# Will this change to a Trainium2 kernel pass its check?

The kernel runs 3 model parts in a row (retnet, hunyuan, clip) on the 8 cores of one Trainium2 chip. It is written with Tile and Bass and kept as a source tree under src/, which a build step joins into one file. The check builds it, runs it in the instruction-level simulator with the race detector on, and compares the outputs with a reference. The source before the change passes.

## The change

~~~diff
--- a/src/hunyuan/layer.py
+++ b/src/hunyuan/layer.py
@@ -77,11 +77,12 @@
     exchanged_tiles(L)
 def project(L):
     L.heads_block = open_block(L, [L.m2, L.xown, L.Kall, L.Vall, *L.mixg], "mod2 xown keys values mix0 mix1")
-    for tt in range(NT):
-        L.before.store(tt)
     L.wm2, plan_m2 = plan_wmod(L, "w_mod2", 22 * 128, 11 * 128)
     L.wo, plan_o = plan_square(L, "w_o", rows="(p t) n -> p t n")
-    L.stream.prefetch("text", [plan_m2, plan_text(L), plan_late_vectors(L) + plan_o])
+    L.stream.prefetch("text", [plan_m2, plan_text(L), plan_late_vectors(L)])
+    for tt in range(4, NT):
+        L.before.store(tt)
+    L.stream.prefetch("w_o", [plan_o])
     text_tiles(L)
     run(L, ORDER_QKV, STEPS)
 def attention(L):
--- a/src/retnet/layer.py
+++ b/src/retnet/layer.py
@@ -52,6 +52,9 @@
     L.y = L.take("own_rows", "y", [P, NB, CW], BF)
     L.handover = Handover(L, "handover.first", NB, CW)
     L.handover.open([f"rows{b}" for b in range(NB)] + names, also)
+def store_rows(L, blocks):
+    for b in blocks:
+        L.handover.store(b)
 def hold_bulk(L):
     L.stream.hold(L.recv.values())
 def settle(L):
--- a/src/schedule.py
+++ b/src/schedule.py
@@ -16,6 +16,7 @@
     modulation_tiles(H)
     retnet.open_handover(R, ["mod01"], [H.m01])
     hunyuan.take_rows(H, R.handover, R.y)
+    retnet.store_rows(R, range(4))
     layers = {"r": (R, retnet.STEPS), "h": (H, hunyuan.STEPS)}
     weave(BETWEEN, layers)
     hunyuan.projection_tiles(H)
~~~

## Review

The change moves the stores of row blocks 0 to 3 into src/schedule.py and blocks 4 and up behind a stream prefetch in src/hunyuan/layer.py. What does the order of calls in src/schedule.py look like around the new store_rows call?

~~~text
$ cat -n src/schedule.py | sed -n '1,70p'
1	from src.clip import layer as clip
2	from src.common.order import weave
3	from src.hunyuan import layer as hunyuan
4	from src.hunyuan.plan import modulation_tiles
5	from src.retnet import layer as retnet
6	BETWEEN = """
7	h:begin0 r:U2 h:zero0 r:D1 h:vec0 r:t2 r:S0 r:U3 h:cond0 h:zero1 r:D2 r:t3 r:S1 h:zero2 r:U4 h:mod0
8	h:stats0 r:D3 h:apply0 r:t4 r:S2 h:stats1 r:U5 h:tables0 h:finish0 r:D4 h:apply1 r:t5 r:S3 h:stats2 r:D5
9	"""
10	LAST_ROWS = "h:turn0 r:S4 h:bias0 h:qkv0 h:apply2 r:S5 h:norm0 h:stats3 h:apply3"
11	def first_layer(R, H):
12	    retnet.start(R)
13	    retnet.attention(R)
14	    retnet.feed_forward(R)
15	    hunyuan.first_weights(H)
16	    modulation_tiles(H)
17	    retnet.open_handover(R, ["mod01"], [H.m01])
18	    hunyuan.take_rows(H, R.handover, R.y)
19	    layers = {"r": (R, retnet.STEPS), "h": (H, hunyuan.STEPS)}
20	    weave(BETWEEN, layers)
21	    hunyuan.projection_tiles(H)
22	    weave(LAST_ROWS, layers)
23	    retnet.hold_bulk(R)
24	def second_layer(R, H, C):
25	    hunyuan.project(H)
26	    retnet.settle(R)
27	    hunyuan.attention(H)
28	    hunyuan.output(H)
29	    hunyuan.cross(H)
30	    hunyuan.second_norm(H)
31	    clip.prefetch(C)
32	    hunyuan.up(H)
33	    clip.prepare(C)
34	def third_layer(H, C):
35	    clip.both_layers(C, hunyuan.down(H), H.handover)
~~~

The stores go through a class called Handover. Where in src is Handover defined, and which lines use its store, open or rows?

~~~text
$ grep -rnE '[Hh]andover|before\.|\.store\(' src
src/retnet/layer.py:2:from src.common.handover import Handover
src/retnet/layer.py:51:def open_handover(L, names, also):
src/retnet/layer.py:53:    L.handover = Handover(L, "handover.first", NB, CW)
src/retnet/layer.py:54:    L.handover.open([f"rows{b}" for b in range(NB)] + names, also)
src/retnet/layer.py:58:    L.handover.all_sent()
src/retnet/ffn.py:58:    L.handover.send(b, y, slice(0, CW), f"rows{b}")
src/hunyuan/layer.py:2:from src.common.handover import Handover
src/hunyuan/layer.py:58:    "mod": lambda L, _: modulate(L, L.wm01, [slice(t, D, KT) for t in range(KT)], L.before.block, L.m01, "mod01"),
src/hunyuan/layer.py:72:def take_rows(L, handover, y):
src/hunyuan/layer.py:73:    L.x, L.y, L.before = [handover.rows(tt, D) for tt in range(NT)], y, handover
src/hunyuan/layer.py:81:        L.before.store(tt)
src/hunyuan/layer.py:124:    L.handover = Handover(L, "handover.second", NT, SL)
src/hunyuan/layer.py:125:    L.down_block = L.handover.open([f"{n}{tt}" for n in ("recv", "rows") for tt in range(NT)], also=L.recv)
src/hunyuan/layer.py:135:    L.handover.all_sent()
src/hunyuan/ffn.py:81:    L.handover.send(tt, o[:], slice(0, SL), f"rows{tt}")
src/schedule.py:17:    retnet.open_handover(R, ["mod01"], [H.m01])
src/schedule.py:18:    hunyuan.take_rows(H, R.handover, R.y)
src/schedule.py:35:    clip.both_layers(C, hunyuan.down(H), H.handover)
src/common/handover.py:5:class Handover:
src/common/handover.py:26:            self.store(b)
src/common/memory.py:22:188256  24576  handover.first        retnet.down       hunyuan.qkv
src/common/memory.py:23:113632  16896  handover.second       hunyuan.down      clip.start
src/clip/layer.py:67:def both_layers(L, before, handover):
src/clip/layer.py:68:    L.rows = handover.rows
src/clip/layer.py:70:    first = [("before", before), ("stores", handover.stores()), ("rows", normalise_rows(L)), ("open", open_up(L))]
~~~

The grep placed Handover in src/common/handover.py. The new call at src/schedule.py comes before weave(BETWEEN), while src/retnet/ffn.py:58 sends the rows in a step. What does store issue, on which queue, and what makes it wait for the rows?

~~~text
$ cat -n src/common/handover.py | sed -n '1,60p'
1	from src.common.exchange import open_block
2	from src.common.names import BF, CORES, P
3	from src.common.planner import Cost
4	from src.common.tiles import rows
5	class Handover:
6	    def __init__(self, L, area, tiles, cols):
7	        self.L, self.sources = L, []
8	        self.landed = [L.take(area, f"rows{b}", [P, CORES, cols], BF) for b in range(tiles)]
9	    def open(self, names, also=()):
10	        self.block = open_block(self.L, [*also, *self.landed], [*names, "sent"])
11	        return self.block
12	    def send(self, b, src, cols, name):
13	        self.block.share(self.landed[b][:, :, cols], src, name, sent="sent")
14	        self.sources.append(src)
15	    def all_sent(self):
16	        self.block.all_sent("sent", len(self.sources), self.sources)
17	    def rows(self, b, n):
18	        return rows(self.landed[b][:])[:, 0:n]
19	    def store(self, b):
20	        sp = self.L.nc.sync
21	        out = self.L.out[b * P:(b + 1) * P, :].rearrange("t (c d) -> t c d", c=CORES)
22	        sp.dma_start(out=out, in_=self.landed[b][:], cond=self.L.m.index(sp) == 0)
23	    def stores(self):
24	        for b, _ in enumerate(self.landed):
25	            yield Cost(("dma", 0.1), needs=[("landed", b)])
26	            self.store(b)
~~~

The retnet layer holds open_handover, settle and hold_bulk beside the new store_rows. How does src/retnet/layer.py open the block and settle?

~~~text
$ cat -n src/retnet/layer.py | sed -n '1,64p'
1	from src.common.exchange import open_block
2	from src.common.handover import Handover
3	from src.common.names import BF, P
4	from src.common.order import chain, run
5	from src.retnet.config import CW, EARLY, NB, ORDER_ATTN, ORDER_FFN, ORDER_LAST_MIX
6	from src.retnet.ffn import (
7	    down_part, finish, gelu, out_proj, residual, second_rms, send_x1, turn_hid, up_proj,
8	)
9	from src.retnet.loads import load_weights
10	from src.retnet.plan import attention_tiles, ffn_tiles, start_tiles
11	from src.retnet.project import evac_g, evac_v, g_proj, qk_quarter, rope, v_proj
12	from src.retnet.retention import fade_scores, norm_gate, norm_stats, scores, send_mix, share_mix, turn_mix, values
13	from src.retnet.start import startup
14	from src.retnet.stats import hold_pool, later_factors, row_stats, setup_fade, setup_tables
15	STEPS = {
16	    "f": later_factors, "W": load_weights,
17	    **{f"q{q}": qk_quarter(n) for n, q in enumerate("abcd")}, "qk": chain(*map(qk_quarter, range(4))),
18	    "v": v_proj, "g": g_proj,
19	    "rope": rope, "V": evac_v, "G": evac_g, "s": scores, "fade": fade_scores, "pv": values,
20	    "ln": norm_stats, "gate": norm_gate, "M": send_mix, "T": turn_mix, "m": share_mix, "o": out_proj, "r": residual,
21	    "O": chain(out_proj, residual), "X": send_x1, "U": chain(second_rms, up_proj, gelu),
22	    "t": turn_hid, "D": down_part, "S": finish,
23	}
24	def start(L):
25	    start_tiles(L)
26	    setup_tables(L)
27	    startup(L)
28	    hold_pool(L, 0)
29	    block = open_block(L, [L.xall], "x")
30	    hold_pool(L, 1)
31	    block.share(L.xall[:], L.xown[:], "x")
32	    L.sent_xt = block.trigger
33	    row_stats(L)
34	    setup_fade(L)
35	def attention(L):
36	    attention_tiles(L)
37	    names = [f"mix{b}" for b in L.mr] + [f"x1_{b}" for b in L.x1r]
38	    L.mix_block = open_block(L, [*L.mr.values(), *L.x1r.values()], names)
39	    run(L, ORDER_ATTN, STEPS)
40	    L.stream.hold([L.gaT, L.cols])
41	    run(L, ORDER_LAST_MIX, STEPS)
42	    L.stream.hold([L.mr[b] for b in range(NB // 2)])
43	def feed_forward(L):
44	    ffn_tiles(L)
45	    later = [b for b in L.x1r if b not in EARLY]
46	    names = [f"x1_{b}" for b in later] + [f"part{b}" for b in L.recv]
47	    L.ffn_block = open_block(L, [*(L.x1r[b] for b in later), *L.recv.values()], names)
48	    share_mix(L, NB - 1)
49	    run(L, ORDER_FFN, STEPS)
50	    L.stream.hold([*(L.mr[b] for b in range(NB // 2, NB)), *L.x1r.values()])
51	def open_handover(L, names, also):
52	    L.y = L.take("own_rows", "y", [P, NB, CW], BF)
53	    L.handover = Handover(L, "handover.first", NB, CW)
54	    L.handover.open([f"rows{b}" for b in range(NB)] + names, also)
55	def hold_bulk(L):
56	    L.stream.hold(L.recv.values())
57	def settle(L):
58	    L.handover.all_sent()
~~~

src/common/exchange.py supplies open_block, on which the handover builds. How does a block open, send and make its readers wait, and which semaphores does it use?

~~~text
$ cat -n src/common/exchange.py | sed -n '1,80p'
1	from contextlib import ExitStack
2	from src.common.names import CHIP
3	from src.common.tiles import rows, slots
4	RING, STREAMS = 36, 4
5	class Exchange:
6	    def __init__(self, m):
7	        self.m, self.scope, self.opened = m, ExitStack(), 0
8	        m.stack.push(self.scope)
9	    def open(self, landing, names, **how):
10	        self.scope.close()
11	        how = dict(stream=f"turn{self.opened % STREAMS}" if self.opened else "first") | how
12	        cc = self.scope.enter_context(self.m.tc.collective(
13	            replica_groups=CHIP, sems=len(names) if self.opened else RING, shared_outs=[t[:] for t in landing], **how))
14	        self.opened += 1
15	        return Block(self.m, cc, names)
16	def open_block(L, landing, names, **how):
17	    return L.m.exchange.open(landing, names.split() if isinstance(names, str) else names, **how)
18	class Block:
19	    def __init__(self, m, cc, names):
20	        self.m, self.cc = m, cc
21	        self.slots = dict(zip(names, list(cc.sems)[-len(names):]))
22	    def share(self, dst, src, name, **how):
23	        self.send(slots(dst), rows(src), name, repeat="R p f -> S p R f", **how)
24	    def send(self, dst, src, name, sent=None, alone=False, **how):
25	        slot, local = self.slots[name], self.slots.get(sent)
26	        inc = self.cc.remote_dma_broadcast_einops(dst, src, remote_sem=slot, local_sem=local, **how)
27	        self.cc.wait_inc(slot, inc, acquire=[dst], block_collective=alone)
28	        self.trigger = self.cc.last_trigger
29	    def all_sent(self, sent, n, sources):
30	        inc = self.m.nc.gpsimd.remote_dma_broadcast_local_sem_inc
31	        self.cc.wait_inc(
32	            self.slots[sent], n * inc, acquire_for_writing=[t[:] for t in sources], block_collective=True)
~~~

The row send is at src/retnet/ffn.py:58. Which engine writes y there, and which step carries it?

~~~text
$ cat -n src/retnet/ffn.py | sed -n '1,75p'
1	from src.common.names import ACTF, ALU, AXX, BF, CORES, F32, P
2	from src.common.norms import sum_squares
3	from src.common.products import summed, turn_strided
4	from src.common.tiles import spread
5	from src.retnet.config import CW, D, DV, EARLY, H, NE, NJ, SUM_ON_PE
6	from src.retnet.plan import x1_tile
7	from src.retnet.stats import mean_square, pow_half
8	def out_proj(L, b):
9	    L.o_ps[b] = summed(L, "o", [P, CW], [(L.mr[b][:, h, j, :], L.wo[:, h, j, :]) for h in range(H) for j in range(NE)])
10	def residual(L, b):
11	    nc = L.nc
12	    L.x1b[b], L.x1[b] = L.rings["x1b"].next(), x1_tile(L, b)
13	    for out in (L.x1b[b], L.x1[b]):
14	        nc.vector.tensor_tensor(out=out[:], in0=L.o_ps[b][:], in1=L.xs[:, b, :], op=ALU.add)
15	    L.x1s[b] = L.rings["x1s"].next()
16	    sum_squares(L, L.rings["x1junk"].next()[:], L.x1[b][:], L.x1s[b][:, NJ * P:].bitcast(F32))
17	def send_x1(L, b):
18	    ps = L.bank("x1", [P, NJ, P], BF)
19	    turn_strided(L, ps, L.x1b[b], NJ)
20	    L.nc.vector.tensor_tensor(
21	        out=L.x1s[b][:, 0:NJ * P].bitcast(BF).rearrange("p (j t) -> p j t", t=P), in0=ps[:],
22	        in1=spread(L.gmT, P), op=ALU.mult,
23	    )
24	    (L.mix_block if b in EARLY else L.ffn_block).share(L.x1r[b][:], L.x1s[b][:], f"x1_{b}")
25	def second_rms(L, b):
26	    ss, mse = L.rings["ss2"].next(), L.rings["mse2"].next()
27	    L.nc.vector.reduce_sum(out=ss[:], in_=L.x1r[b][:, :, NJ * P:].bitcast(F32).rearrange("p c o -> p (c o)"), axis=AXX)
28	    mean_square(L, mse[:], ss[:])
29	    L.rs2[b] = L.rings["rs2"].next()
30	    pow_half(L, L.rs2[b][:], mse[:])
31	def up_proj(L, b):
32	    L.u_ps[b] = summed(L, "u", [P, DV], [
33	        (L.x1r[b][:, c, j * P:(j + 1) * P].bitcast(BF), L.wup[:, c, j, :]) for c in range(CORES) for j in range(NJ)])
34	def gelu(L, b):
35	    L.hid[b] = L.rings["hid"].next()
36	    L.nc.scalar.activation(L.hid[b][:], L.u_ps[b][:], ACTF.Gelu_apprx_tanh, scale=L.rs2[b][:])
37	def turn_hid(L, b):
38	    L.hidT[b] = L.rings["hidT"].next()
39	    turn_strided(L, L.bank("hidT", [P, NE, P], BF), L.hid[b], NE, L.hidT[b])
40	def down_part(L, b):
41	    part = L.rings["part"].next()
42	    for c0 in range(0, D, DV):
43	        cols = slice(c0, c0 + DV)
44	        ps = summed(L, "d", [P, DV], [(L.hidT[b][:, j, :], L.wdn[j][:, cols]) for j in range(NE)])
45	        L.nc.scalar.copy(part[:, cols], ps[:])
46	    L.ffn_block.send(L.recv[b][:], part[:], f"part{b}", rearrange="R p (S n) -> S p R n", sizes={"n": CW})
47	def finish(L, b):
48	    add, r, y = L.nc.vector.tensor_tensor, L.recv[b], L.y[:, b, :]
49	    if b < SUM_ON_PE:
50	        t = L.sums4
51	        add(out=t[:], in0=r[:, 0:4, :], in1=r[:, 4:8, :], op=ALU.add)
52	        add(out=t[:, 0:2, :], in0=t[:, 0:2, :], in1=t[:, 2:4, :], op=ALU.add)
53	        add(out=t[:, 0, :], in0=t[:, 0, :], in1=t[:, 1, :], op=ALU.add)
54	        total = t[:, 0, :]
55	    else:
56	        total = summed(L, "sum", [P, CW], [(L.ident[:], r[:, c, :]) for c in range(CORES)])[:]
57	    add(out=y, in0=total, in1=L.x1[b][:], op=ALU.add)
58	    L.handover.send(b, y, slice(0, CW), f"rows{b}")
~~~

src/common/memory.py places handover.first at 188256 for 24576 bytes. Which other regions overlap that, and until when does each live?

~~~text
$ cat -n src/common/memory.py | sed -n '1,80p'
1	STAGES = (
2	    "retnet.start retnet.attention retnet.ffn retnet.down "
3	    "hunyuan.qkv hunyuan.attention hunyuan.query hunyuan.cross hunyuan.up hunyuan.down clip.start clip.layers"
4	).split()
5	END = 212832
6	PLAN = """
7	0       256    ident                 retnet.start      clip.layers
8	
9	256     9632   retnet.keep           retnet.start      retnet.down
10	9888    24672  retnet.xts            retnet.start      retnet.down
11	34560   56320  retnet.proj           retnet.start      retnet.attention
12	34560   36864  retnet.ffn            retnet.ffn        retnet.down
13	71424   16512  retnet.x1             retnet.ffn        retnet.down
14	90880   20480  retnet.right          retnet.start      retnet.attention
15	105216  6144   retnet.hid            retnet.ffn        retnet.down
16	111360  7840   retnet.small          retnet.start      retnet.down
17	119200  11328  retnet.early          retnet.start      retnet.ffn
18	130528  32768  retnet.weights        retnet.start      retnet.ffn
19	163296  49152  retnet.landing        retnet.start      retnet.ffn
20	
21	143200  3072   own_rows              retnet.down       hunyuan.qkv
22	188256  24576  handover.first        retnet.down       hunyuan.qkv
23	113632  16896  handover.second       hunyuan.down      clip.start
24	
25	256     33728  hunyuan.heads         hunyuan.qkv       hunyuan.cross
26	33984   384    hunyuan.rstd          hunyuan.cross     hunyuan.up
27	34560   13824  hunyuan.text          hunyuan.qkv       hunyuan.attention
28	34560   11072  hunyuan.own           hunyuan.query     hunyuan.up
29	45632   2112   hunyuan.x2tok         hunyuan.query     hunyuan.down
30	48384   30976  hunyuan.w_o           hunyuan.qkv       hunyuan.query
31	48384   16896  hunyuan.w_up          hunyuan.cross     hunyuan.up
32	65280   8448   hunyuan.part          hunyuan.up        hunyuan.down
33	79360   8448   hunyuan.residual      hunyuan.query     hunyuan.up
34	88992   8288   hunyuan.qkv           retnet.down       hunyuan.attention
35	97280   6688   hunyuan.bias_rows     retnet.down       hunyuan.qkv
36	97280   15936  hunyuan.scores        hunyuan.attention hunyuan.attention
37	88992   17856  hunyuan.cross         hunyuan.query     hunyuan.cross
38	88992   5632   hunyuan.down          hunyuan.up        hunyuan.down
39	208736  2112   hunyuan.o             hunyuan.down      hunyuan.down
40	96160   2112   hunyuan.xb            hunyuan.up        hunyuan.up
41	106848  4608   hunyuan.up            hunyuan.up        hunyuan.up
42	113632  5632   hunyuan.w_mod2        hunyuan.qkv       hunyuan.qkv
43	119264  11264  hunyuan.norm          retnet.down       hunyuan.qkv
44	113632  16896  hunyuan.gathered      hunyuan.query     hunyuan.up
45	130528  12672  hunyuan.keep          retnet.down       hunyuan.down
46	146400  16896  hunyuan.hT            hunyuan.qkv       hunyuan.qkv
47	163296  11616  hunyuan.w_qkv         retnet.down       hunyuan.qkv
48	143200  30976  hunyuan.w_co          hunyuan.attention hunyuan.cross
49	174880  2112   hunyuan.mixT          hunyuan.query     hunyuan.query
50	143200  16896  hunyuan.recv          hunyuan.down      hunyuan.down
51	174912  11264  hunyuan.w_mod01       retnet.down       hunyuan.qkv
52	176992  30976  hunyuan.w_cq          hunyuan.attention hunyuan.query
53	176992  16896  hunyuan.w_mod345      hunyuan.cross     hunyuan.cross
54	193888  5632   hunyuan.gate          hunyuan.cross     hunyuan.up
55	208736  2112   hunyuan.x1b           hunyuan.query     hunyuan.query
56	176992  16896  hunyuan.w_down        hunyuan.up        hunyuan.down
57	199520  9216   hunyuan.hid           hunyuan.up        hunyuan.down
58	
59	256     20480  clip.w_qkv            hunyuan.up        clip.layers
60	20736   2560   clip.masks            hunyuan.up        clip.layers
61	23296   2048   clip.small            hunyuan.up        clip.layers
62	25344   6400   clip.part             hunyuan.down      clip.layers
63	31744   2240   clip.first            hunyuan.up        clip.start
64	33984   10240  clip.normed           hunyuan.down      clip.start
65	33984   14208  clip.mlp              clip.layers       clip.layers
66	48384   25600  clip.w_up             clip.start        clip.layers
67	73984   12800  clip.h                hunyuan.down      clip.layers
68	86784   1920   clip.recv_c           hunyuan.down      clip.layers
69	88704   6400   clip.norm             clip.start        clip.layers
70	95328   2560   clip.voth             hunyuan.down      clip.layers
71	98272   7680   clip.w_o              hunyuan.up        clip.layers
72	105952  7680   clip.recv             hunyuan.down      clip.layers
73	113632  25600  clip.w_down           clip.layers       clip.layers
74	139232  19456  clip.softmax          clip.start        clip.layers
75	160096  15360  clip.yall             hunyuan.up        clip.layers
76	176992  7040   clip.heads            clip.start        clip.layers
77	184032  3200   clip.x                clip.start        clip.layers
78	187232  6400   clip.hid              clip.start        clip.layers
79	193888  5120   clip.koth             hunyuan.down      clip.layers
80	199520  7680   clip.y                clip.start        clip.layers
~~~

The reads show Handover.store at src/common/handover.py:19-22 issues a DMA on nc.sync without its own wait, and the landed tiles are acquired by wait_inc in src/common/exchange.py:27, reached from finish at src/retnet/ffn.py:58. The first hazard is a store built before these acquires. Where does lib define wait_inc?

~~~text
$ grep -rnE 'shared_outs|def wait_inc|acquire_for_writing|def collective' lib/concourse
(library or docs, not printed)
~~~

The grep gave the wait_inc definition at lib/concourse/tile.py:727. Which earlier accesses does wait_inc order, and which accesses does it leave free?

~~~text
$ cat -n lib/concourse/tile.py | sed -n '702,781p'
(library or docs, not printed)
~~~

lib/concourse/tile.py:739-742 says that later reads of acquired buffers wait for arrivals, so a store traced earlier has no such wait. The lines read do not settle what the send of rows does about an earlier local read. Which src lines set manual orders?

~~~text
$ grep -rnE 'TileContext|race|NaN|nan|scheduler|priority|manual|manifest|reuse_waits|def take|def at\b|def keep' src
src/main.py:16:        stack.enter_context(tc.manual_schedule())
src/retnet/plan.py:1:from src.common.arena import Tenant
src/retnet/plan.py:27:        super().__init__(m, Tenant(m.arena, "retnet"), ins, out)
src/hunyuan/layer.py:72:def take_rows(L, handover, y):
src/hunyuan/plan.py:1:from src.common.arena import Tenant
src/hunyuan/plan.py:10:        super().__init__(m, Tenant(m.arena, "hunyuan"), ins, out)
src/hunyuan/plan.py:13:    def keep(self, name, shape, dtype=F32):
src/common/products.py:25:def keep_warm(m, ps, const, n):
src/common/arena.py:30:    def at(self, name, shape, dtype, offset=0):
src/common/arena.py:33:    def take(self, name, shape, dtype):
src/common/arena.py:46:class Tenant:
src/common/arena.py:54:    def take(self, area, name, shape, dtype=F32):
src/common/arena.py:56:    def at(self, area, name, shape, dtype=F32, offset=0):
src/common/order.py:23:    m.tc.add_manual_dep(later.ins, earlier.ins.name, DATA, reason=reason)
src/common/planner.py:42:    def __init__(self, banks, priority, block):
src/common/planner.py:44:        self.priority, self.block = priority, block
src/common/planner.py:58:        strands = [Strand(n, g, i, self.priority.get(n, ())) for i, (n, g) in enumerate(strands)]
src/clip/plan.py:1:from src.common.arena import Tenant
src/clip/plan.py:26:        super().__init__(m, Tenant(m.arena, "clip"), ins, out)
~~~

The grep showed tc.manual_schedule in src/main.py:16. Which lib lines raise on a read of unwritten or retired tile memory?

~~~text
$ grep -rnE '(read|reads|reading|Read).{0,60}(uninit|unwritten|never been written|no longer|not been written|released|before it (is|was) written|has not written|nothing wrote|never wrote)' lib/concourse
(library or docs, not printed)
~~~

The grep pointed to lib/concourse/bass_interp_rust.pyi:462, which hints that the simulator raises by default on unwritten bytes or another tensor's bytes. When is that check made and is it on by default?

~~~text
$ cat -n lib/concourse/bass_interp_rust.pyi | sed -n '445,485p'
(library or docs, not printed)
~~~

The pyi lines 461-463 showed that the simulator's check is on by default and raises when a read finds unwritten bytes or another tensor's. What does the check report for stores built ahead of their arrivals?

## Verdict

1. The change calls Handover.store for blocks 0 to 3 before weave(BETWEEN) at src/schedule.py:20. The stores stood in project, src/hunyuan/layer.py:80-81.
2. store (src/common/handover.py:20-22) is a plain nc.sync DMA out of landed[b], executed where the index is 0. The bytes come from handover.send, called in finish (src/retnet/ffn.py:58), steps S0 to S3 of BETWEEN. The arrival wait is wait_inc with acquire=[dst] (src/common/exchange.py:27).
3. By lib/concourse/tile.py:739-742, this core's reads and writes of the acquired buffer that are traced later wait for that arrival. In the old order the stores were traced after it. Now they are traced before the sends and the waits, and under manual_schedule (src/main.py:16) they likely keep that place on the sync queue.
4. landed[b] is a tile taken in handover.first at 188256 (src/common/memory.py:22), over bytes of retnet.landing at line 19. The simulator's shadow memory raises by default on unwritten bytes or another tensor's, so core 0's first store likely raises. This hazard weighs most.
5. The peers' sends into landed[b] have no seen order with core 0's store, so a data race is likely too. The read likely comes earlier.
6. w_o keeps its area (src/common/memory.py:30). Blocks 4 and up are traced after S4 and S5, but stand behind the text prefetch. The queue order at that place stays open, weighed as minor.

Forecast: bad read.

## The check

~~~text
tile_stack_retnet_hunyuan_clip.py: 49 modules, 2855 lines
E   concourse.bass_interp.WorkerFailure: Worker process crashed during simulation: 1 (exit code 1)
E   Worker 1 raised RuntimeError: Attempt to read data for sbuf tensor rows0_259_1802 (id: 206) accessed memory that's potentially conflicting with
E     - mr3_46_619 (debug: Some(OpDebugInfo(OpDebugInfoData { op_name: None, tensorizer_id: None, filename: Some("tile_stack_retnet_hunyuan_clip.py"), lineno: Some(269), bass_funcname: Some("common_arena__Arena.place"), kernel_name: Some("test_tile_stack_retnet_hunyuan_clip:timed_kernel"), 
E    [len(self.mem_ids) = 790]
E   caused by RuntimeError: in instruction I-1811: OpDebugInfo(OpDebugInfoData { op_name: None, tensorizer_id: None, filename: Some("tile_stack_retnet_hunyuan_clip.py"), lineno: Some(1741), bass_funcname: Some("common_handover__Handover.store"), kernel_name: Some("test_tile_stack_retnet_hunyuan_clip:timed_kernel"), 
1 failed
~~~

## Finding the cause

The output shows that core 0's read at Handover.store of tensor rows0_259_1802 found bytes last written through mr3_46_619, an early read, traced before S0. Open for the repair is the ring of 36 load semaphores. What does the startup section in src/retnet/start.py take, and which waits does it have?

~~~text
$ cat -n src/retnet/start.py | sed -n '1,75p'
1	from src.common.names import ALU, BF, CORES, F32, P
2	from src.common.norms import sum_squares
3	from src.common.products import keep_warm, product
4	from src.common.relay import Relay
5	from src.common.tiles import spread
6	from src.common.vectors import columns
7	from src.retnet.config import (
8	    CW, DV, FIRST, GR, GRANULES, LATER, LATER_W, NB, NJ, ORDER_START, WARM, XPARTS,
9	)
10	from src.retnet.loads import first_loads
11	def startup(L):
12	    own = {n: L.tc.alloc_semaphore("st_" + n) for n in ("tp", "ev", "acc", "sq")}
13	    v, g = ([L.bank(kind, [P, DV]) for _ in FIRST] for kind in "vg")
14	    qk = [L.bank("qk", [P, 4, P]) for _ in range(2)]
15	    done = {
16	        (own["acc"], 1): [t[:] for t in (*v, *g, L.wv, L.wg)],
17	        (own["acc"], 2): [t[:] for t in (qk[0], L.wq, L.wk, *(L.xT[b] for b in FIRST))],
18	    }
19	    with L.stream.section("startup", first_loads(L), done) as loaded:
20	        sem = loaded | own
21	        for engine in (L.nc.sync, L.nc.scalar):
22	            L.m.index(engine)
23	        squares = Squares(L, sem)
24	        feed = Feed(L, sem, v, g, qk)
25	        feed.array()
26	        feed.movers(squares.count)
27	        at = feed.at
28	        last_x = max(at[b, GRANULES - 1] for b in FIRST)
29	        for name, count, tiles in (
30	            ("ev", at["own"], [L.cols]), ("ev", at["own", NB - 1], [L.xown]), ("ev", at["rope", 1], L.turn),
31	            ("ev", last_x, [L.gaT]), ("tp", len(feed.moves), [L.ident, L.ones, L.ga8, L.own, *L.cs]),
32	            ("tp", last_x, [L.xr]), ("sq", squares.count, [L.sums, L.xs, L.squares]), ("ev", feed.last_of(1), [qk[1]]),
33	        ):
34	            done.setdefault((sem[name], count), []).extend(t[:] for t in tiles)
35	    L.milestones = (sem["v7"], 16), (sem["q1"], 16)
36	    L.v_ps, L.g_ps, L.qk_ps = (dict(enumerate(banks)) for banks in (v, g, qk))
37	class Squares:
38	    def __init__(self, L, sem):
39	        self.L, self.sem, self.count = L, sem, 0
40	        for name, (b0, b1, part) in XPARTS.items():
41	            L.nc.scalar.wait_ge(sem[name], 16)
42	            for b in range(b0, b1):
43	                self.add(L.xr[:, b, 2 * part * CW:2 * (part + 1) * CW], L.sums[:, b, part:part + 1])
44	        L.nc.scalar.wait_ge(sem["own"], 32)
45	        for i in range(LATER):
46	            self.add(L.xs[:, len(FIRST) + i, :], L.xown[:, LATER_W - 2 * LATER:].bitcast(F32)[:, i:i + 1])
47	    def add(self, src, total):
48	        if self.count:
49	            self.L.nc.scalar.wait_ge(self.sem["sq"], self.count)
50	        sum_squares(self.L, self.L.squares[:, 0:src.shape[1]], src, total).then_inc(self.sem["sq"], 1)
51	        self.count += 1
52	class Feed(Relay):
53	    def __init__(self, L, sem, v, g, qk):
54	        flat = lambda t: (t[:].rearrange("p a t -> p (a t)") if len(t.shape) == 3 else t[:]).bitcast(BF)
55	        super().__init__(L, [flat(t) for t in (*qk, v[2], g[2])], sem["tp"], sem["ev"])
56	        self.sem, self.v, self.g, self.qk = sem, v, g, qk
57	    def load(self, name, count=16):
58	        self.wait(self.sem[name], count)
59	    def piece(self, key, pieces, move, k=None):
60	        self.turned(key, pieces, move, len(self.moves) % 2 if k is None else k)
61	    def turn_x(self, gr, b):
62	        L = self.L
63	        for name, (b0, b1, part) in XPARTS.items():
64	            if part == gr and b0 <= b < b1:
65	                self.load(name)
66	        pieces = [L.xr[:, b, c * CW + j:(c + 1) * CW:NJ] for c in (2 * gr, 2 * gr + 1) for j in range(NJ)]
67	        self.piece((b, gr), pieces, lambda room: L.nc.vector.tensor_tensor(
68	            out=L.xT[b][:, 2 * gr:2 * gr + 2].rearrange("p c j t -> p (c j) t"),
69	            in0=room[:, 0:GR * P].rearrange("p (k t) -> p k t", t=P),
70	            in1=spread(L.gaT[:, 2 * gr:2 * gr + 2, :].rearrange("p c j -> p (c j)"), P), op=ALU.mult,
71	        ), b + 1 if gr == 0 else None)
72	    def own_columns(self):
73	        L, out, n = self.L, self.qk[0], 2 * CW
74	        for name, count in (("own", 32), ("gm", 16), ("ld", 16)):
75	            self.load(name, count)
~~~

Stores traced behind the arrivals would likely hold the sync queue until their rows arrive, so other sync work near LAST_ROWS matters. Which lines of src issue work on nc.sync or the bulk queue?

~~~text
$ grep -rnE 'nc\.sync|queues\[|dma_start|queue=' src
src/retnet/start.py:21:        for engine in (L.nc.sync, L.nc.scalar):
src/hunyuan/loads.py:49:    return [heads.load(n, row_of(ins[n]), 1, queue="small") for n in ("g_qn", "g_kn", "g_cqn", "g_ckn")] + [
src/hunyuan/loads.py:50:        heads.load("b_cq", ins["b_cq"].rearrange("(h e) -> h e", e=E), 16, queue="small")]
src/common/handover.py:20:        sp = self.L.nc.sync
src/common/handover.py:22:        sp.dma_start(out=out, in_=self.landed[b][:], cond=self.L.m.index(sp) == 0)
src/common/stream.py:18:        self.queues = {"bulk": nc.sync, "small": nc.scalar, "own": nc.gpsimd}
src/common/stream.py:31:                    self.queues["bulk"].wait_ge(group, 1)
src/common/stream.py:34:                    queue, src = self.queues[load.queue], load.src() if callable(load.src) else load.src
src/common/stream.py:37:                    queue.dma_start(out=load.out, in_=src).then_inc(sems[n], 16)
src/common/stream.py:44:            one = self.queues[load.queue].dma_start(out=load.out, in_=load.src)
src/common/stream.py:56:        seen_by(self.queues["bulk"], tiles)
src/common/vectors.py:8:    def load(self, name, src, rows, at=None, cols=slice(None), queue="bulk"):
src/clip/output.py:32:        engine = nc.scalar if ch is not CHUNKS[0] and b % 2 else nc.sync
src/clip/output.py:33:        engine.dma_start(out=rows[b], in_=L.t["yall"][b * BLK:(b + 1) * BLK, RUNS.index(s)])
src/clip/start.py:26:    die = L.m.index(L.nc.sync) // GROUP
src/clip/loads.py:20:            loads.append(stack.load(name, L.ins[name][:, :].rearrange("l (m p) -> (l m) p", p=P), 2 * MT, at, queue=queue))
src/clip/loads.py:23:            loads.append(stack.load(name, src, 2 * LAYERS, at, queue="own" if name == "b_v01" else queue))
~~~

The changed schedule decides where the store call can stand. Where does it stand between take_rows, the two weaves and hold_bulk?

~~~text
$ cat -n src/schedule.py | sed -n '6,36p'
6	BETWEEN = """
7	h:begin0 r:U2 h:zero0 r:D1 h:vec0 r:t2 r:S0 r:U3 h:cond0 h:zero1 r:D2 r:t3 r:S1 h:zero2 r:U4 h:mod0
8	h:stats0 r:D3 h:apply0 r:t4 r:S2 h:stats1 r:U5 h:tables0 h:finish0 r:D4 h:apply1 r:t5 r:S3 h:stats2 r:D5
9	"""
10	LAST_ROWS = "h:turn0 r:S4 h:bias0 h:qkv0 h:apply2 r:S5 h:norm0 h:stats3 h:apply3"
11	def first_layer(R, H):
12	    retnet.start(R)
13	    retnet.attention(R)
14	    retnet.feed_forward(R)
15	    hunyuan.first_weights(H)
16	    modulation_tiles(H)
17	    retnet.open_handover(R, ["mod01"], [H.m01])
18	    hunyuan.take_rows(H, R.handover, R.y)
19	    retnet.store_rows(R, range(4))
20	    layers = {"r": (R, retnet.STEPS), "h": (H, hunyuan.STEPS)}
21	    weave(BETWEEN, layers)
22	    hunyuan.projection_tiles(H)
23	    weave(LAST_ROWS, layers)
24	    retnet.hold_bulk(R)
25	def second_layer(R, H, C):
26	    hunyuan.project(H)
27	    retnet.settle(R)
28	    hunyuan.attention(H)
29	    hunyuan.output(H)
30	    hunyuan.cross(H)
31	    hunyuan.second_norm(H)
32	    clip.prefetch(C)
33	    hunyuan.up(H)
34	    clip.prepare(C)
35	def third_layer(H, C):
36	    clip.both_layers(C, hunyuan.down(H), H.handover)
~~~

The late loads and the w_o plan come from src/hunyuan/loads.py. Which loads do plan_late_vectors, plan_square and plan_text put into the sections?

~~~text
$ cat -n src/hunyuan/loads.py | sed -n '1,80p'
1	from src.common.names import BF, P
2	from src.common.stream import Load, Tiled
3	from src.common.tiles import row_of
4	from src.common.vectors import Stack
5	from src.hunyuan.config import D, D_TXT, E, HID, HT, KT, SL
6	def plan_cond(L):
7	    L.cond = L.keep("cond", [1, SL], BF)
8	    return [Load(L.cond[:], L.ins["cond"][:, :], "small", L.cond)]
9	def plan_wmod(L, area, c0, n, pieces=1):
10	    m = n // pieces
11	    src, out, plan, late = L.ins["w_mod"], [], [], []
12	    for i in range(pieces):
13	        wa = L.at(area, "wma", [P, m], BF, 4 * i * m)
14	        wb = L.at(area, "wmb", [48, m], BF, 4 * i * m + 2 * m)
15	        cols = slice(c0 + i * m, c0 + i * m + m)
16	        plan.append(Load(wa[:], src[0:128, cols], tile=wa))
17	        late.append(Load(wb[:], src[128:176, cols], tile=wb))
18	        out.append((wa, wb))
19	    return out, plan + late
20	def plan_wqkv(L):
21	    for i in range(3):
22	        L.wqkv[i] = L.take("w_qkv", "wqkv", [P, KT, SL], BF)
23	    return [Load(L.wqkv[i][:], L.ins[n].rearrange("(p t) n -> p t n", t=KT), tile=L.wqkv[i])
24	            for i, n in enumerate(("w_q", "w_k", "w_v"))]
25	def plan_text(L):
26	    L.memx = L.at("text", "memx", [P, 2, D_TXT], BF)
27	    L.wckv = L.at("text", "wckv", [P, 2, 8, SL], BF, 8192)
28	    weights = [Load(L.wckv[:, i, :, :], L.ins[n].rearrange("(p t) n -> p t n", t=8), tile=L.wckv)
29	               for i, n in enumerate(("w_ck", "w_cv"))]
30	    return [Load(L.memx[:], L.ins["mem"].rearrange("(t p) n -> p t n", p=P), tile=L.memx), *weights]
31	def plan_square(L, name, rows="(t p) n -> p t n", per=2):
32	    w = Tiled(L, name, KT, D, per)
33	    return w, w.loads(L.ins[name].rearrange(rows, p=P))
34	def plan_up(L):
35	    L.wup = Tiled(L, "w_up", KT, HID, 3)
36	    return L.wup.loads(L.ins["w_up"].rearrange("(t p) n -> p t n", p=P))
37	def plan_down(L):
38	    L.wdn = Tiled(L, "w_down", HT, D, 2)
39	    return L.wdn.loads(L.ins["w_down"].rearrange("(t p) n -> p t n", p=P))
40	def bias_rows(L):
41	    ins = L.ins
42	    L.bm01r = L.take("bias_rows", "bm01r", [1, 2 * D], BF)
43	    L.bqkvr = L.take("bias_rows", "bqkvr", [1, 3 * SL], BF)
44	    return [Load(L.bm01r[:], row_of(ins["b_mod"][0:2 * D]), "small")] + [
45	        Load(L.bqkvr[:, i * SL:(i + 1) * SL], row_of(ins[n]), "small") for i, n in enumerate(("b_q", "b_k", "b_v"))]
46	def head_rows(L):
47	    ins, heads = L.ins, Stack(L, "keep", "headT", 20, E)
48	    L.heads = heads
49	    return [heads.load(n, row_of(ins[n]), 1, queue="small") for n in ("g_qn", "g_kn", "g_cqn", "g_ckn")] + [
50	        heads.load("b_cq", ins["b_cq"].rearrange("(h e) -> h e", e=E), 16, queue="small")]
51	def plan_late_vectors(L):
52	    ins, vec, loads = L.ins, Stack(L, "keep", "vecT", 83), []
53	    L.vec = vec
54	    for name, lo in (("b_mod", 2 * D), ("b_o", 0), ("b_co", 0), ("b_down", 0), ("b_up", 0)):
55	        n = ins[name].shape[0] // 128 - lo // 128
56	        loads.append(vec.load(name, ins[name][lo:lo + 128 * n].rearrange("(m p) -> m p", p=128), n))
57	    L.bckv = L.keep("bckv", [P, 2 * SL], BF)
58	    return loads + [Load(L.bckv[:, i * SL:(i + 1) * SL], row_of(ins[n]).to_broadcast([P, SL]), tile=L.bckv)
59	                    for i, n in enumerate(("b_ck", "b_cv"))]
~~~

The grep showed the direct sync DMAs, the sections and the hold on the bulk queue; the steps of BETWEEN show S0 to S3 all before the projection tiles. start.py did not show the size of first_loads, so the ring count stays open. Does the check accept the stores once they are built behind their arrivals?

The message names a read of sbuf tensor rows0_259_1802 that finds bytes last written through mr3_46_619, in instruction I-1811, built by Handover.store. The added line src/schedule.py:19 traces the stores of blocks 0 to 3 before weave(BETWEEN). The rows are sent, and their arrivals declared by wait_inc with acquire=[dst], in finish (src/retnet/ffn.py:58), that is in steps S0 to S3 of BETWEEN. A core's accesses to the acquired buffer wait for the arrivals when they are traced after that wait_inc; a store traced earlier has no such wait. Core 0 therefore reads landed[0] while the bytes of RetNet's landing area from 163296 still lie under the area handover.first at 188256. The stores belong after weave(BETWEEN), where S0 to S3 have been traced.

~~~diff
--- a/src/schedule.py
+++ b/src/schedule.py
@@ -16,9 +16,9 @@
     modulation_tiles(H)
     retnet.open_handover(R, ["mod01"], [H.m01])
     hunyuan.take_rows(H, R.handover, R.y)
-    retnet.store_rows(R, range(4))
     layers = {"r": (R, retnet.STEPS), "h": (H, hunyuan.STEPS)}
     weave(BETWEEN, layers)
+    retnet.store_rows(R, range(4))
     hunyuan.projection_tiles(H)
     weave(LAST_ROWS, layers)
     retnet.hold_bulk(R)
~~~

The check likely passes: each store of blocks 0 to 3 then waits for the arrival of its rows, and the stores still stand ahead of hold_bulk and the text prefetch on the sync queue. The open risk is the one extra ring semaphore taken by the w_o section.

~~~text
tile_stack_retnet_hunyuan_clip.py: 49 modules, 2855 lines
Relative error of output 0 in the simulator: 4.580e-03
Relative error of output 1 in the simulator: 5.368e-03
Relative error of output 2 in the simulator: 6.748e-03
1 passed
~~~

The fix was run again with one part left out at a time (lines of the changed kernel):
- src/schedule.py:19: needed; without it: E   concourse.bass_interp.WorkerFailure: Worker process crashed during simulation: 1 (exit code 1)
- src/schedule.py:22: needed; without it: E   AssertionError: relative error 8.159380e-01 > 2e-2 in output 0

## Why

The change called retnet.store_rows(R, range(4)) in src/schedule.py ahead of weave(BETWEEN), whose steps S0 to S3 run finish. There, src/retnet/ffn.py:58 sends the rows, and Block.send in src/common/exchange.py declares their arrival by wait_inc with acquire=[dst]. Handover.store, a DMA on nc.sync, was thus traced before the arrivals it needed. The run stopped at its read of tile rows0_259_1802, potentially conflicting with mr3_46_619. With the call moved behind weave(BETWEEN) and the split prefetch kept, the check passed; with the early call left in, a worker crashed again. The runs do not show whether the peers' sends also raced with the early store.

In these runs, the check failed with stores of handover rows traced before the steps that send those rows, and passed with them traced after those steps.

Read before the verdict: src/schedule.py:1-70, src/common/handover.py:1-60, src/retnet/layer.py:1-64, src/common/exchange.py:1-80, src/retnet/ffn.py:1-75, src/common/memory.py:1-80, lib/concourse/tile.py:702-781, lib/concourse/bass_interp_rust.pyi:445-485.
